# Will this change to a Trainium2 kernel pass its check?

The kernel runs 3 model parts in a row (unet, rnnt, qwen05) on the 8 cores of one Trainium2 chip. It is written with Tile and Bass and kept as a source tree under src/, which a build step joins into one file. The check builds it, runs it in the instruction-level simulator with the race detector on, and compares the outputs with a reference. The source before the change passes.

## The change

~~~diff
--- a/src/unet/attention.py
+++ b/src/unet/attention.py
@@ -1,20 +1,22 @@
 from src.common.matmul import accumulate
 from src.common.shapes import ACT, BF16, D, P
 from src.common.softmax import divided, exponents, turn
-from src.unet.config import HEADS, OWN, ROWS, RUNS, TILES
+from src.unet.config import OWN, ROWS, RUNS, TILES
 class Attention:
     def __init__(self, k, q, k_all, v_all, vec):
         self.k, self.q, self.k_all, self.v_all, self.vec = k, q, k_all, v_all, vec
         self.mix, self.p, self.tot, self.pt = k.sb("mix", [P, TILES, OWN], BF16), {}, {}, {}
-    def scores(self, h):
-        k, (j, half) = self.k, divmod(h, 2)
-        part = slice(half * D, half * D + D)
-        keys = self.k_all[part, :, j * OWN : (j + 1) * OWN].rearrange("p r (i s) -> p i r s", i=RUNS)
-        ps = k.ps("s_ps", [OWN, RUNS, 8, 16], h)
+    def scores(self, j):
+        k, keys = self.k, self.k_all[:, :, j * OWN : (j + 1) * OWN].rearrange("p r (i s) -> p i r s", i=RUNS)
+        ps = [k.ps("s_ps", [OWN, RUNS, 8, 16], half) for half in range(2)]
         for lo, hi in ((0, 4), (4, RUNS)):
-            k.nc.tensor.matmul(ps[:, lo:hi], lhsT=self.q[part, j, :], rhs=keys[:, lo:hi], start=True, stop=True)
-        self.p[h] = k.sb(f"p{h % 3}", [OWN, ROWS], BF16)
-        self.tot[h] = exponents(k, "u", ps[:].rearrange("q i r s -> q (i r s)"), self.p[h][:], h % 3)
+            for half in range(2):
+                part = slice(half * D, half * D + D)
+                k.nc.tensor.matmul(ps[half][:, lo:hi], lhsT=self.q[part, j, :], rhs=keys[part, lo:hi], start=True, stop=True)
+        for half in range(2):
+            h = 2 * j + half
+            self.p[h] = k.sb(f"p{h % 3}", [OWN, ROWS], BF16)
+            self.tot[h] = exponents(k, "u", ps[half][:].rearrange("q i r s -> q (i r s)"), self.p[h][:], h % 3)
     def turned(self, h):
         k = self.k
         k.nc.vector.reciprocal(out=self.tot[h][:], in_=self.tot[h][:])
@@ -35,12 +37,11 @@
             k.nc.tensor.transpose(ps[:], self.pair[:].rearrange("q a d -> q (a d)"), k.consts.ident[:OWN, :OWN])
             k.nc.scalar.activation(out=self.mix[:, j, :], in_=ps[:], func=ACT.Identity, bias=self.vec["b_v"][:, j : j + 1], scale=1.0)
     def run(self):
-        for step in range(HEADS + 2):
-            if step < HEADS:
-                self.scores(step)
-            if 1 <= step <= HEADS:
-                self.turned(step - 1)
-            if step >= 2:
-                self.mixed(step - 2)
+        for j in range(TILES + 1):
+            if j < TILES:
+                self.scores(j)
+            for h in (2 * j - 2, 2 * j - 1) if j else ():
+                self.turned(h)
+                self.mixed(h)
         return self.mix
 
~~~

## Review

Nothing has been printed yet except the change, which pairs the score matmuls of two heads and runs turned and mixed directly after each other. This read asks what the whole of src/unet/attention.py looks like before the change, in particular what turned and mixed allocate and read.

~~~text
$ cat -n src/unet/attention.py | sed -n '1,60p'
1	from src.common.matmul import accumulate
2	from src.common.shapes import ACT, BF16, D, P
3	from src.common.softmax import divided, exponents, turn
4	from src.unet.config import HEADS, OWN, ROWS, RUNS, TILES
5	class Attention:
6	    def __init__(self, k, q, k_all, v_all, vec):
7	        self.k, self.q, self.k_all, self.v_all, self.vec = k, q, k_all, v_all, vec
8	        self.mix, self.p, self.tot, self.pt = k.sb("mix", [P, TILES, OWN], BF16), {}, {}, {}
9	    def scores(self, h):
10	        k, (j, half) = self.k, divmod(h, 2)
11	        part = slice(half * D, half * D + D)
12	        keys = self.k_all[part, :, j * OWN : (j + 1) * OWN].rearrange("p r (i s) -> p i r s", i=RUNS)
13	        ps = k.ps("s_ps", [OWN, RUNS, 8, 16], h)
14	        for lo, hi in ((0, 4), (4, RUNS)):
15	            k.nc.tensor.matmul(ps[:, lo:hi], lhsT=self.q[part, j, :], rhs=keys[:, lo:hi], start=True, stop=True)
16	        self.p[h] = k.sb(f"p{h % 3}", [OWN, ROWS], BF16)
17	        self.tot[h] = exponents(k, "u", ps[:].rearrange("q i r s -> q (i r s)"), self.p[h][:], h % 3)
18	    def turned(self, h):
19	        k = self.k
20	        k.nc.vector.reciprocal(out=self.tot[h][:], in_=self.tot[h][:])
21	        self.pt[h] = k.sb(f"pt{h % 2}", [P, RUNS, OWN], BF16)
22	        turn(k, self.p.pop(h), RUNS, k.ps("pt_ps", [P, RUNS, OWN], h, dtype=BF16), self.pt[h],
23	             k.nc.vector.tensor_copy if h % 2 else k.nc.scalar.copy)
24	    def mixed(self, h):
25	        k, (j, half) = self.k, divmod(h, 2)
26	        ps = k.ps("mix_ps", [OWN, D])
27	        first = accumulate(k.nc, ps[:], ((self.pt[h][:, i, :], self.v_all[:, i, h * D : h * D + D]) for i in range(RUNS)))
28	        if h == 0:
29	            k.stream.window("values", first)
30	        if half == 0:
31	            self.pair = k.sb(f"pair{j % 2}", [OWN, 2, D], BF16)
32	        divided(k, self.pair[:, half, :], ps[:], self.tot.pop(h)[:])
33	        if half:
34	            ps = k.ps("pair_ps", [P, OWN], dtype=BF16)
35	            k.nc.tensor.transpose(ps[:], self.pair[:].rearrange("q a d -> q (a d)"), k.consts.ident[:OWN, :OWN])
36	            k.nc.scalar.activation(out=self.mix[:, j, :], in_=ps[:], func=ACT.Identity, bias=self.vec["b_v"][:, j : j + 1], scale=1.0)
37	    def run(self):
38	        for step in range(HEADS + 2):
39	            if step < HEADS:
40	                self.scores(step)
41	            if 1 <= step <= HEADS:
42	                self.turned(step - 1)
43	            if step >= 2:
44	                self.mixed(step - 2)
45	        return self.mix
~~~

The file shows that p is named by h % 3, and in the changed run the scores of heads 2j and 2j+1 precede turned of head 2j-2, whose p name equals that of head 2j+1; s_ps and pt_ps also carry an index. This grep asks where sb, ps and their names are defined in src.

~~~text
$ grep -rnE 'def (sb|ps|exponents|divided|turn|accumulate|window)\b|s_ps|pt_ps|mix_ps|pair_ps' src
src/qwen/project.py:9:    return column_sums(k, "rms_ps", sq, n)
src/qwen/attention.py:21:        w, ps = h * EACH + i, k.ps("qs_ps", [ROWS, WINDOWS, CORES, RUN], GROUPS * i + g)
src/qwen/attention.py:33:        turn(k, self.p.pop((i, g)), self.h * EACH + i + 1, k.ps("qpt_ps", [P, WINDOWS, ROWS], dtype=BF16), self.pt[i, g],
src/qwen/attention.py:37:        ps, pair = k.ps("qmix_ps", [ROWS, GROUPS, D]), k.sb(f"q_pair{self.h}", [ROWS, GROUPS, D], BF16)
src/banks.py:2:    "x_ps": (6,), "groups_ps": (0, 1, 2, 3), "vec_ps": (7,), "hc_ps": (6,), "trig_ps": (6,), "out_ps": (7,), "warm_ps": (5,),
src/banks.py:4:    "s_ps": (0, 2), "pt_ps": (4, 5), "mix_ps": (6,), "pair_ps": (7,), "o_ps": (0, 1, 2, 3),
src/banks.py:6:    "kv_ps": (5,), "rms_ps": (6, 5), "krot_ps": (6,), "q_ps": (7,), "qrot_ps": (6,),
src/banks.py:7:    "vt_ps": (6,), "qs_ps": (4, 5, 2, 3), "qpt_ps": (6,), "qmix_ps": (7,), "qback_ps": (7,), "qo_ps": (4,),
src/common/output.py:7:    def turn(self, y):
src/common/arena.py:15:    def sb(self, name, shape, dtype=F32, at=None):
src/common/arena.py:18:    def ps(self, name, shape, n=0, dtype=F32):
src/common/stream.py:27:    def window(self, name, gate=None):
src/common/matmul.py:1:def accumulate(nc, out, pairs, last=False):
src/common/groupnorm.py:16:        ps = k.ps("groups_ps", [P, 3, P], j)
src/common/softmax.py:2:def exponents(k, name, scores, p, slot):
src/common/softmax.py:8:def turn(k, p, blocks, ps, out, copy):
src/common/softmax.py:13:def divided(k, out, mixed, tot):
src/common/kernel.py:8:    def sb(self, *args, **kw):
src/common/kernel.py:10:    def ps(self, *args, **kw):
src/unet/attention.py:13:        ps = k.ps("s_ps", [OWN, RUNS, 8, 16], h)
src/unet/attention.py:22:        turn(k, self.p.pop(h), RUNS, k.ps("pt_ps", [P, RUNS, OWN], h, dtype=BF16), self.pt[h],
src/unet/attention.py:26:        ps = k.ps("mix_ps", [OWN, D])
src/unet/attention.py:34:            ps = k.ps("pair_ps", [P, OWN], dtype=BF16)
~~~

The grep showed s_ps on banks 0 and 2, pt_ps on 4 and 5, mix_ps on 6 and pair_ps on 7 in src/banks.py; sb and ps are defined in src/common/arena.py. This read asks how Arena places a tile.

~~~text
$ cat -n src/common/arena.py | sed -n '1,50p'
1	from src.common.shapes import F32, P, nbytes
2	RING = 0, 154368
3	KEEP = 154368, 158528
4	ACTS = 158528, 212480
5	BANK = 2048
6	def lay(start, end, items):
7	    out, at = {}, start
8	    for name, size in items:
9	        out[name], at = at, at + (size + 31) // 32 * 32
10	    assert at <= end, f"plan needs {at - end} bytes more"
11	    return out
12	class Arena:
13	    def __init__(self, sbuf, psum, plan, banks):
14	        self.sbuf, self.psum, self.plan, self.banks = sbuf, psum, plan, banks
15	    def sb(self, name, shape, dtype=F32, at=None):
16	        at = self.plan[name] if at is None else at
17	        return self.sbuf.tile(list(shape), dtype, name=name, tag=name, offset=at)
18	    def ps(self, name, shape, n=0, dtype=F32):
19	        cols, bank = 1, self.banks[name][n % len(self.banks[name])]
20	        for size in shape[1:]:
21	            cols *= size
22	        assert shape[0] <= P and bank * BANK + cols * nbytes(dtype) <= 8 * BANK, name
23	        return self.psum.tile(list(shape), dtype, name=name, tag=f"{name}{bank}", offset=bank * BANK)
~~~

The earlier grep pointed to src/common/softmax.py for exponents, turn and divided. This read asks which engines write and read the p, u and tot tiles there, and how the slot number enters their names.

~~~text
$ cat -n src/common/softmax.py | sed -n '1,40p'
1	from src.common.shapes import ACT, ALU, AX, F32
2	def exponents(k, name, scores, p, slot):
3	    nc, rows = k.nc, scores.shape[0]
4	    low, tot = (k.sb(f"{name}_{n}{slot}", [rows, 1], F32) for n in ("max", "sum"))
5	    nc.vector.tensor_reduce(out=low[:], in_=scores, axis=AX.X, op=ALU.max, negate=True)
6	    nc.scalar.activation(out=p, in_=scores, func=ACT.Exp, bias=low[:], scale=1.0, accum_out=tot[:])
7	    return tot
8	def turn(k, p, blocks, ps, out, copy):
9	    rows = p.shape[0]
10	    for b in range(blocks):
11	        k.nc.tensor.transpose(ps[:, b, :], p[:, b * 128 : b * 128 + 128], k.consts.ident[:rows, :rows])
12	    copy(out[:, :blocks, :], ps[:, :blocks, :])
13	def divided(k, out, mixed, tot):
14	    k.nc.vector.tensor_scalar(out=out, in0=mixed, scalar1=tot, scalar2=None, op0=ALU.mult)
~~~

The softmax file shows u_max and u_sum written by vector and scalar, with the transposes in turn reading p. The name grep did not show where SBUF names such as p0, pt0 and pair0 receive their places. This grep asks which lines of src mention those names in a table of places.

~~~text
$ grep -rnE '"(p[0-2]|pt[01]|pair[01]|mix|u[0-2]?|u_[a-z0-9]+)"' src
src/unet/plan.py:8:    ("p0", 1536), ("p1", 1536), ("p2", 1536), ("pt0", 1152), ("pt1", 1152), ("u_max0", 32), ("u_sum0", 32), ("u_max1", 32), ("u_sum1", 32), ("u_max2", 32), ("u_sum2", 32), ("mix", 960), ("pair0", 256), ("pair1", 256), ("rows0", 1280),
src/unet/plan.py:11:PLAN["mask_f"], PLAN["trig_rows"] = PLAN["mix"], PLAN["q_own"]
src/unet/attention.py:8:        self.mix, self.p, self.tot, self.pt = k.sb("mix", [P, TILES, OWN], BF16), {}, {}, {}
src/unet/attention.py:17:        self.tot[h] = exponents(k, "u", ps[:].rearrange("q i r s -> q (i r s)"), self.p[h][:], h % 3)
~~~

Line 8 of src/unet/plan.py gives one place per p and u_ name. Lines 15 to 17 of src/common/arena.py place a tile at a fixed plan offset with its name as tag, and h % 3 gives p0 and u_sum0 both to head 0 and to head 3, which is scored before turned(0). This grep asks which pages explain the offset argument and the scheduler's order.

~~~text
$ grep -rnE 'offset=N|manual_schedule|stale tile|pool\.tile\(|same tag|tile'"'"'s release|released' docs
(library or docs, not printed)
~~~

The docs grep pointed to line 48 of docs/trainium-docs/programming-models/02-tile.md, which describes overlapping offset tiles. This read asks for the exact rule on when an earlier tile is released.

~~~text
$ cat -n docs/trainium-docs/programming-models/02-tile.md | sed -n '14,68p'
(library or docs, not printed)
~~~

The source lines printed so far do not show whether the instruction order is fixed. This grep asks where src fixes an order by manual_schedule, issue_after, fences or critical sections.

~~~text
$ grep -rnE 'manual_schedule|issue_after|tile_critical|declare_fence|add_dep|priority|schedule\(' src
src/common/section.py:9:        self.guard = k.tc.tile_critical(name=name, done=self.done)
src/common/stream.py:35:        with tc.tile_critical(name="load_" + load.name, done={(sem, 16 * len(load.pieces)): [w]}):
src/common/batch.py:4:    with k.tc.tile_critical(name=name, done={(sem, 16 * len(dmas)): [tile]}):
src/common/order.py:14:    with k.tc.manual_schedule(engines={e.PE, e.Activation, e.DVE, e.SP}):
~~~

The page states at line 48, for tiles placed by offset, that Tile holds a tile's first write back until those tiles that were written before it on the same bytes have had their last use, and the grep pointed to a manual schedule at src/common/order.py line 14. This read asks which engines run under it.

~~~text
$ cat -n src/common/order.py | sed -n '1,30p'
1	from contextlib import contextmanager
2	from concourse import mybir
3	SYNC = mybir.DependencyInfo(mybir.DependencyClass.Sync, mybir.DependencyReason.DATA)
4	QUEUE = mybir.DependencyInfo(mybir.DependencyClass.NoSync, mybir.DependencyReason.SCHED_ONLY)
5	def behind(k, ins, other):
6	    if other is not None:
7	        k.tc.add_manual_dep(ins, other.ins.name, SYNC, reason="held back")
8	def queued(k, ins, other):
9	    if other is not None and not k.by_hand:
10	        k.tc.add_manual_dep(ins, other.ins.name, QUEUE, reason="queued")
11	@contextmanager
12	def by_hand(k):
13	    e = mybir.EngineType
14	    with k.tc.manual_schedule(engines={e.PE, e.Activation, e.DVE, e.SP}):
15	        k.by_hand = True
16	        yield
17	        k.by_hand = False
18	def through(chain):
19	    for _ in chain:
20	        pass
~~~

The file src/common/order.py holds the manual schedule, without showing whether it surrounds the run of unet. This grep asks which files of src use the functions of src/common/order.py and where unet is run.

~~~text
$ grep -rnE 'common\.order|in_order|ordered|behind\(|unet\.(run|first|begin|prepare)|Unet\(' src
src/schedule.py:2:from src.common.order import by_hand, through
src/schedule.py:17:        unet, rnnt, qwen = Unet(k, pid), Rnnt(k, pid), Qwen(k, pid)
src/schedule.py:18:        unet.begin()
src/schedule.py:19:        unet.prepare()
src/schedule.py:20:        unet.first()
src/schedule.py:23:        y0, rows0 = unet.run()
src/common/warm.py:1:from src.common.order import queued
src/common/output.py:2:from src.common.order import behind
src/common/output.py:20:        behind(self.k, engine.dma_start(out=out, in_=self.every[:, :, :, :]).ins, after)
src/common/stream.py:2:from src.common.order import behind
src/common/stream.py:36:            behind(k, tc.active_crit_inst, gate)
src/common/batch.py:1:from src.common.order import queued
src/common/order.py:5:def behind(k, ins, other):
src/unet/qkv.py:4:from src.common.order import queued
~~~

The docs grep pointed to docs/trainium-docs/programming-models/02-tile.md line 184 on the manual schedule. This read asks how listed engines issue there and what the page says of a wait that stands in the written order ahead of its own cause.

~~~text
$ cat -n docs/trainium-docs/programming-models/02-tile.md | sed -n '180,225p'
(library or docs, not printed)
~~~

Line 14 of order.py lists PE, Activation, DVE and SP, and line 206 of the page says of a manual schedule that the kernel has to be written in an order that can run, and that the compile stops where an instruction needs a pool slot which nothing frees except one written behind it on its own engine. The grep pointed to src/schedule.py line 23 for unet.run. This read asks whether that line lies inside by_hand.

~~~text
$ cat -n src/schedule.py | sed -n '1,45p'
1	from src.common.consts import Consts
2	from src.common.order import by_hand, through
3	from src.common.stream import Stream
4	from src.qwen.layer import Qwen
5	from src.qwen.load import loads as qwen_loads
6	from src.rnnt.layer import Rnnt
7	from src.rnnt.load import loads as rnnt_loads
8	from src.unet.layer import Unet
9	from src.unet.load import loads as unet_loads
10	from src.windows import WINDOWS
11	A, B = 0, 1
12	def run(k):
13	    pid = k.nc.partition_id()
14	    k.stream = Stream(k, unet_loads(k.ins) + rnnt_loads(k.ins) + qwen_loads(k.ins), WINDOWS)
15	    with by_hand(k):
16	        k.consts = Consts(k)
17	        unet, rnnt, qwen = Unet(k, pid), Rnnt(k, pid), Qwen(k, pid)
18	        unet.begin()
19	        unet.prepare()
20	        unet.first()
21	        rnnt.prepare()
22	        qwen.prepare()
23	        y0, rows0 = unet.run()
24	        rnnt.begin(y0)
25	        rnnt.steps(0, 2)
26	        rows0.turn(y0)
27	        rows0.send()
28	        through(rnnt.finish(A))
29	        qwen.begin(A, rnnt.y1[A])
30	        projections = qwen.project(0, A)
31	        next(projections), next(projections)
32	        rnnt.steps(2, 4)
33	        through(projections)
34	    through(qwen.attend(0, A))
35	    through(rnnt.finish(B))
36	    qwen.begin(B, rnnt.y1[B])
37	    through(qwen.side(0, B))
38	    through(qwen.feed(0, A))
39	    for rows in rnnt.rows:
40	        rows.send()
41	    through(qwen.side(1, A))
42	    through(qwen.feed(0, B))
43	    through(qwen.side(1, B))
44	    through(qwen.feed(1, A))
45	    rows2 = qwen.result(A)
~~~

Line 23 of src/schedule.py lies inside by_hand at line 15, so the written order of Activation is fixed there; the rule used is that of lines 48 and 206 of the Tile page. The remaining question is whether the build finds the cycle between exp of head 3 and the copy of pt0.

## Verdict

1. The change scores heads 2j and 2j+1 before turned and mixed of heads 2j-2 and 2j-1. Names still turn by h % 3 (p, u_sum), so head 3 takes p0 and u_sum0 while head 0 is unturned. Before, step 3 scored head 3 after turned(0) in step 1 and mixed(0) in step 2.
2. src/common/arena.py line 17 and src/unet/plan.py line 8 give each name one place. For tiles placed by offset, Tile makes a tile's first write wait for the last use of those written before it on the same bytes (02-tile.md line 48), so an overwrite is likely excluded.
3. The cycle: the activation of head 3 (softmax.py line 6) writes p0 and u_sum0. The last use of the old u_sum0 is divided(0) on vector, which needs mix_ps of head 0, whose matmuls read pt0. As h = 0 is even, scalar.copy fills pt0 (attention.py line 23), written after head 3's activation on the same engine.
4. src/schedule.py lines 15 and 23 put unet.run inside by_hand; order.py line 14 lists Activation, so the copy cannot pass. Line 206 of the page asks for a written order that can run; this one likely cannot.
5. s_ps keeps banks 0 and 2 by half, and pt_ps, pt and pair keep their indices.

Forecast: deadlock.

## The check

~~~text
tile_stack_unet_rnnt_qwen05.py: 41 modules, 1220 lines
E   concourse.bass_interp.DeadlockException: Deadlock detected!
E   Tile kv_all0_1887 (needed by I-1889, InstRemoteDMABroadcastHostgenTriggerAnt from src/common/exchange.py:8) is waiting for a slot of tag 'kv_all0' (without tag= or offset=, a tile's tag is its name) of pool 'arena' (bufs=1); live tiles on the bytes of that tag's free slots: x2_575.
E   Tile kv_all1_2632 (needed by I-2634, InstRemoteDMABroadcastHostgenTriggerAnt from src/common/exchange.py:8) is waiting for a slot of tag 'kv_all1' (without tag= or offset=, a tile's tag is its name) of pool 'arena' (bufs=1); live tiles on the bytes of that tag's free slots: v_all_774.
E   Tile w_qwen_gate1_3425 (needed by I-4467, InstRemoteWaitInc from src/common/stream.py:35) is waiting for a slot of tag 'w_qwen_gate1' (without tag= or offset=, a tile's tag is its name) of pool 'arena' (bufs=1); live tiles on the bytes of that tag's free slots: w_rnnt_in_930.
E   Tile h_all0_2391 (needed by I-2393, InstRemoteDMABroadcastHostgenTriggerAnt from src/common/exchange.py:8) is waiting for a slot of tag 'h_all0' (without tag= or offset=, a tile's tag is its name) of pool 'arena' (bufs=1); live tiles on the bytes of that tag's free slots: k_all_772, q_own_844.
E   Tile u_sum0_910 (needed by I-912, InstActivation from src/common/softmax.py:6) is waiting for a slot of tag 'u_sum0' (without tag= or offset=, a tile's tag is its name) of pool 'arena' (bufs=1); all of that tag's slots are held by u_sum0_889.
E   If the tiles on a line above must be live at the same time, raise bufs= for their tag or give some of them another tag.
E   If tiles on the same bytes must be live at the same time, give one of them other bytes, for example with offset= or a larger ring window.
Core 0 deadlocked waiting for tile slot kv_all0_1887 (space=SB, bytes=131072, tag=Some("kv_all0_arena_95")) in I-1889
Core 0 deadlocked waiting for tile slot kv_all1_2632 (space=SB, bytes=131072, tag=Some("kv_all1_arena_95")) in I-2634
Core 0 deadlocked waiting for tile slot w_qwen_gate1_3425 (space=SB, bytes=1089536, tag=Some("w_qwen_gate1_arena_95")) in I-4467
Core 0 deadlocked waiting for tile slot h_all0_2391 (space=SB, bytes=458752, tag=Some("h_all0_arena_95")) in I-2393
Core 0 deadlocked waiting for tile slot u_sum0_910 (space=SB, bytes=4096, tag=Some("u_sum0_arena_95")) in I-912
(cores stuck: [0]; every core's waits and its program are in check.log)
1 failed
~~~

## Finding the cause

The output confirms the stop at the build: u_sum0_910 for I-912 of softmax.py line 6 waits for u_sum0_889. A fourth slot would likely cure that, but line 10 of src/unet/plan.py lays LATE in REST, imported from src/qwen/plan.py. This read asks how large REST is and which names share it.

~~~text
$ cat -n src/qwen/plan.py | sed -n '1,40p'
1	from src.common.arena import ACTS, lay
2	SHARED = ACTS[0], ACTS[0] + 14976
3	REST = SHARED[1], ACTS[1]
4	ITEMS = []
5	for h in range(2):
6	    ITEMS += [(f"{name}{h}", size) for name, size in (
7	        ("q_xa", 896), ("q_xb", 896), ("q_xg", 896), ("q_sq", 448), ("q_v", 128), ("q_y", 128), ("q_t", 128), ("q_h", 448),
8	        ("kv_t", 256), ("kv_b", 128), ("k_cos", 128), ("k_sin", 128), ("kv_send", 128), ("kv_all", 1024), ("v_keys", 512),
9	        ("q_q", 448), ("q_mix", 448), ("q_pair", 256), ("h_all", 3584), ("hid", 2560), ("qp", 1024), ("qpt", 896), ("qw_max0", 32), ("qw_sum0", 32), ("qw_max1", 32), ("qw_sum1", 32), ("gate", 1024), ("rows1", 1280))]
10	ITEMS += [("q_f", 896), ("q_b", 448), ("q_cos", 896), ("q_sin", 896)]
11	PLAN = lay(*SHARED, [(f"{name}{h}", 3584) for h in range(2) for name in ("part", "parts")]) | lay(*REST, ITEMS)
12	for h in range(2):
13	    PLAN[f"q_out{h}"] = PLAN[f"q_h{h}"]
14	    PLAN[f"rows2{h}"] = PLAN[f"h_all{h}"]
15	    PLAN[f"v_flat{h}"] = PLAN[f"q_xg{h}"]
16	    for g in range(2):
17	        PLAN[f"qp{h}0{g}"], PLAN[f"qp{h}1{g}"] = PLAN[f"qp{g}"], PLAN[f"hid{h}"] + 1024 * g
18	PLAN["last_rows"] = PLAN["q_xa0"]
~~~

The output lists other waiting tiles such as kv_all0 and h_all0, whose bytes overlap x2, k_all and q_own of the unet. The rnnt plan may share the range too. This read asks what that plan places and at which range.

~~~text
$ cat -n src/rnnt/plan.py | sed -n '1,40p'
1	from src.common.arena import lay
2	from src.qwen.plan import SHARED
3	FIRST = [("h_init", 160), ("cell", 320), ("hc_rows", 1280), ("y0", 960)]
4	ITEMS = FIRST + [("trail", 640)] + [(f"{n}{b}", size) for b in range(2) for n, size in (("sig", 576), ("tan", 192), ("prod", 192), ("tcell", 192))]
5	ITEMS += [("r_x0", 640), ("r_x1", 640), ("r_xb", 320), ("r_c", 640), ("r_sq", 320), ("r_v", 128), ("r_y", 128), ("r_t", 128), ("r_h", 320), ("r_hid", 640)]
6	ITEMS += [("r_out0", 320), ("r_out1", 320)]
7	PLAN = lay(*SHARED, ITEMS)
8	PLAN["x_twice"] = PLAN["r_x1"]
~~~

The output names tile u_sum0_910 but shows one core and five waits in short. This grep asks which lines of check.log speak of u_sum, p0 or p1, to see what else stands behind the stop.

~~~text
$ grep -rnE 'u_sum|u_max|p0_|p1_|pt0_|softmax\.py' check.log
2:Core 0, ins I-922, InstTensorCopy from src/common/softmax.py:12 deadlocked waiting for instruction I-912, InstActivation from src/common/softmax.py:6 to start in instruction I-922
3:Core 0, ins I-924, InstMatmult from src/common/matmul.py:3 deadlocked waiting for instruction I-922, InstTensorCopy from src/common/softmax.py:12 to complete in instruction I-924
4:Core 0, ins I-925, InstMatmult from src/common/matmul.py:3 deadlocked waiting for instruction I-922, InstTensorCopy from src/common/softmax.py:12 to complete in instruction I-925
6:Core 0, ins I-926, InstMatmult from src/common/matmul.py:3 deadlocked waiting for instruction I-922, InstTensorCopy from src/common/softmax.py:12 to complete in instruction I-926
8:Core 0, ins I-927, InstMatmult from src/common/matmul.py:3 deadlocked waiting for instruction I-922, InstTensorCopy from src/common/softmax.py:12 to complete in instruction I-927
10:Core 0, ins I-928, InstMatmult from src/common/matmul.py:3 deadlocked waiting for instruction I-922, InstTensorCopy from src/common/softmax.py:12 to complete in instruction I-928
12:Core 0, ins I-929, InstMatmult from src/common/matmul.py:3 deadlocked waiting for instruction I-922, InstTensorCopy from src/common/softmax.py:12 to complete in instruction I-929
128:Core 0, ins I-982, InstTensorScalarPtr from src/common/softmax.py:14 deadlocked waiting for instruction I-929, InstMatmult from src/common/matmul.py:3 to complete in instruction I-982
129:Core 0, ins I-983, InstReciprocal from src/unet/attention.py:22 deadlocked waiting for instruction I-982, InstTensorScalarPtr from src/common/softmax.py:14 to start in instruction I-983
130:Core 0, ins I-986, InstMatmult from src/common/softmax.py:11 deadlocked waiting for instruction I-929, InstMatmult from src/common/matmul.py:3 to start in instruction I-986
131:Core 0, ins I-987, InstMatmult from src/common/softmax.py:11 deadlocked waiting for instruction I-986, InstMatmult from src/common/softmax.py:11 to start in instruction I-987
132:Core 0, ins I-988, InstMatmult from src/common/softmax.py:11 deadlocked waiting for instruction I-986, InstMatmult from src/common/softmax.py:11 to start in instruction I-988
133:Core 0, ins I-988, InstMatmult from src/common/softmax.py:11 deadlocked waiting for instruction I-987, InstMatmult from src/common/softmax.py:11 to start in instruction I-988
134:Core 0, ins I-989, InstMatmult from src/common/softmax.py:11 deadlocked waiting for instruction I-988, InstMatmult from src/common/softmax.py:11 to start in instruction I-989
135:Core 0, ins I-989, InstMatmult from src/common/softmax.py:11 deadlocked waiting for instruction I-987, InstMatmult from src/common/softmax.py:11 to start in instruction I-989
136:Core 0, ins I-989, InstMatmult from src/common/softmax.py:11 deadlocked waiting for instruction I-986, InstMatmult from src/common/softmax.py:11 to start in instruction I-989
[cut]
~~~

Line 11 of src/qwen/plan.py lays the qwen ITEMS in the same REST, so a slot appended after rows0 likely meets tiles at the end of ITEMS such as q_cos. This grep asks where src allocates the tiles at both ends of that range: groups, last_rows, q_xa, q_xb, q_f, q_b, q_cos, q_sin.

~~~text
$ grep -rnE 'groups\b|last_rows|q_xa|q_xb|q_xg|"q_f"|"q_b"|q_cos|q_sin' src
src/qwen/layer.py:17:        x, n = self.k.sb(f"q_xa{h}", [P, TILES, OWN], F32), y1.shape[1]
src/qwen/layer.py:31:        self.x[h] = add_attention(k, l, h, self.x[h], attention.mix, f"q_xb{h}")
src/qwen/layer.py:44:    def settle(self, h, name="q_xa", dtype=F32):
src/qwen/feed.py:8:    nc, xg, out = k.nc, k.sb(f"q_xg{h}", [P, TILES, OWN], F32), k.sb(f"q_h{h}", [P, TILES, OWN], BF16)
src/qwen/project.py:34:    f, lo, hi = k.sb("q_f", [P, PER, OWN], F32), slice(0, D), slice(D, P)
src/qwen/project.py:40:    f, b, q = pair_heads(k, ps, factor), k.sb("q_b", [P, PER, OWN], BF16), k.sb(f"q_q{h}", [P, EACH, PER, RUN], BF16)
src/qwen/project.py:43:    rotate(k, ("q_cos", "q_sin"), b[:], trig[:, 2:4], rot, rot_ps[:], q[:].rearrange("p i m s -> p m i s"),
src/qwen/project.py:47:    xg = k.sb(f"q_xg{h}", [P, TILES, OWN], BF16)
src/qwen/plan.py:7:        ("q_xa", 896), ("q_xb", 896), ("q_xg", 896), ("q_sq", 448), ("q_v", 128), ("q_y", 128), ("q_t", 128), ("q_h", 448),
src/qwen/plan.py:10:ITEMS += [("q_f", 896), ("q_b", 448), ("q_cos", 896), ("q_sin", 896)]
src/qwen/plan.py:15:    PLAN[f"v_flat{h}"] = PLAN[f"q_xg{h}"]
src/qwen/plan.py:18:PLAN["last_rows"] = PLAN["q_xa0"]
src/common/output.py:22:        every = self.k.sb("last_rows", [self.own, CORES, self.ch], BF16)
src/common/exchange.py:8:    with k.tc.collective(replica_groups=ALL, shared_outs=[dst], sems=1, stream=stream) as cc:
src/common/groupnorm.py:5:def membership(k, width, groups, size):
src/common/groupnorm.py:6:    member = k.sb("member", [groups, width], BF16)
src/common/groupnorm.py:13:    nc, out = k.nc, k.sb("groups", [P, tiles, 3, P], BF16)
src/common/groupnorm.py:32:def group_scale(k, every, groups, gain, bias, count, eps):
src/common/groupnorm.py:39:            mm = nc.tensor.matmul(ps[:, j], lhsT=groups[:, i, j - i + 1, :], rhs=every[:, :, :, :, i], start=i == near[0], stop=i == near[-1])
src/unet/layer.py:23:        self.groups = group_matrix(self.k, self.member, TILES)
src/unet/layer.py:26:        self.y, sums = first_half(self.k, self.xT, self.every, self.vec, self.groups, self.edges)
src/unet/layer.py:29:        k, vec, groups = self.k, self.vec, self.groups
src/unet/layer.py:30:        x2, sums = second_half(k, self.xT, self.y, self.every, vec, groups, self.edges)
src/unet/layer.py:31:        h, ready = normed(k, x2, share_sums(k, sums, self.own)[0], vec, groups)
src/unet/plan.py:6:    ("groups", 3840), ("gn_sums", 64), ("gn_own", 64), ("gn_all", 512), ("gn_tot", 64), ("gn_a", 32), ("gn_b", 32), ("gn_t", 32), ("cbias", 32),
src/unet/qkv.py:9:def normed(k, x2, every, vec, groups):
src/unet/qkv.py:11:    a, b, first, last = group_scale(k, every, groups, vec["g_at"], vec["b_at"], COUNT, EPS)
src/unet/resnet.py:44:def first_half(k, xT, every, vec, groups, edges):
src/unet/resnet.py:48:    a, b, first, last = group_scale(k, every, groups, vec["g_r1"], vec["b_r1"], COUNT, EPS)
src/unet/resnet.py:62:def second_half(k, xT, y, every, vec, groups, edges):
src/unet/resnet.py:64:    a, b, first, last = group_scale(k, every, groups, vec["g_r2"], vec["b_r2"], COUNT, EPS)
~~~

The same lines leave open what qwen.prepare holds during the attention, as src/schedule.py line 22 places it before unet.run. This grep asks which tiles are made by prepare of the qwen layer.

~~~text
$ grep -rnE 'def |k\.sb\(|load\.' src/qwen/layer.py
9:    def __init__(self, k, pid):
11:        self.tables = load.Tables(k, pid)
13:    def prepare(self):
16:    def begin(self, h, y1):
17:        x, n = self.k.sb(f"q_xa{h}", [P, TILES, OWN], F32), y1.shape[1]
21:    def project(self, l, h):
25:    def attend(self, l, h):
35:    def side(self, l, h):
38:    def feed(self, l, h):
39:        hid = self.k.sb(f"hid{h}", [P, len(UNIT_TILES), TOKENS], BF16)
44:    def settle(self, h, name="q_xa", dtype=F32):
46:    def result(self, h):
~~~

Line 11 of src/qwen/layer.py makes load.Tables, likely from src/qwen/load.py. This read asks which tiles that file writes and whether these are kept for later, as q_cos may be.

~~~text
$ cat -n src/qwen/load.py | sed -n '1,60p'
1	import numpy as np
2	from concourse import bass
3	from src.common.batch import batch
4	from src.common.shapes import ALU, BF16, D, F32, P
5	from src.common.stream import Load, matrix
6	from src.common.vectors import columns, load_rows, rows_of
7	from src.qwen.config import CH, GROUPS, LAYERS, NEVER, PER, RUN, SCALE, TILES, WINDOWS
8	def loads(ins):
9	    out = []
10	    for l in range(LAYERS):
11	        out += [matrix(f"qwen_{name}{l}", ins["qwen05_w_" + name][l]) for name in ("k", "v", "q", "gate", "up", "down")]
12	        w_o = ins["qwen05_w_o"][l].rearrange("(g m d) n -> g d m n", g=GROUPS, m=PER)
13	        out.append(Load(f"qwen_o{l}", TILES, CH, [((slice(g * D, g * D + D), slice(0, TILES), slice(0, CH)), w_o[g]) for g in range(GROUPS)]))
14	    return out
15	def vectors(k):
16	    rows = []
17	    for l in range(LAYERS):
18	        rows += [((name, l), rows_of(k.ins["qwen05_" + name][l])) for name in ("g_a", "b_k", "b_v", "g_m")]
19	        rows.append((("b_q", l), k.ins["qwen05_b_q"][l].rearrange("(g m d) -> m g d", g=GROUPS, m=PER)))
20	    return load_rows(k, "qwen_vec", rows, [k.nc.sync])
21	def trig_rows(k, pid):
22	    rows = k.sb("trig_rows", [WINDOWS * RUN, 2, 4, 32], BF16)
23	    dmas = [(rows[i * RUN : (i + 1) * RUN, n, 0, :], k.ins["qwen05_" + name][bass.ds(pid * RUN + i * P, RUN), :])
24	            for n, name in enumerate(("cos", "sin")) for i in range(WINDOWS)]
25	    return batch(k, "trig_rows", rows, dmas, [k.nc.sync])
26	def trig(k, rows):
27	    nc, own = k.nc, WINDOWS * RUN
28	    nc.vector.tensor_copy(rows[:, :, 1:4, :], rows[:, :, 0:1, :].to_broadcast([own, 2, 3, 32]))
29	    ps = k.ps("trig_ps", [P, 2, own], dtype=BF16)
30	    for n in range(2):
31	        nc.tensor.transpose(ps[:, n, :], rows[:, n].rearrange("t a b -> t (a b)"), k.consts.ident[:own, :own])
32	    out = k.sb("trig", [P, 4, own], BF16)
33	    nc.vector.tensor_copy(out[:, 0:2, :], ps[:])
34	    nc.vector.tensor_scalar(out=out[:, 2:4, :], in0=ps[:], scalar1=SCALE, scalar2=None, op0=ALU.mult)
35	    return out
36	def mask_rows(k, pid):
37	    table = np.where(np.arange(P)[:, None] >= np.arange(P)[None, :], 0.0, NEVER).astype(np.float32)
38	    dram, rows = k.nc.inline_tensor(table, name="qwen_mask"), k.sb("mask_f", [RUN, P], F32)
39	    return batch(k, "qwen_mask", rows, [(rows[:], dram[bass.ds(pid * RUN, RUN), :])], [k.nc.sync])
40	def mask(k, full):
41	    nc, rows = k.nc, k.sb("mask", [RUN, P], BF16)
42	    nc.vector.tensor_copy(rows[:], full[:])
43	    spread = k.sb("spread", [RUN, PER, RUN], BF16)
44	    nc.gpsimd.memset(spread[:], 0.0)
45	    nc.gpsimd.affine_select(out=spread[:], in_=spread[:], pattern=[[0, PER], [-1, RUN]], compare_op=ALU.not_equal, fill=1.0, base=0, channel_multiplier=1)
46	    return rows, spread
47	def rotation(k):
48	    nc, rot = k.nc, k.sb("rot", [P, GROUPS, 2, 32], BF16)
49	    nc.gpsimd.memset(rot[:], 0.0)
50	    for half, base, fill in ((0, -32, -1.0), (1, 0, 1.0)):
51	        view = rot[:, :, half, :]
52	        nc.gpsimd.affine_select(out=view, in_=view, pattern=[[-D, GROUPS], [-1, 32]], compare_op=ALU.not_equal, fill=fill, base=base, channel_multiplier=1)
53	    return rot[:].rearrange("p g h d -> p (g h d)")
54	class Tables:
55	    def __init__(self, k, pid):
56	        self.vec_rows, self.trig_rows, self.mask_rows = vectors(k), trig_rows(k, pid), mask_rows(k, pid)
57	    def prepare(self, k):
58	        self.vec, self.trig, self.rot = columns(k, "qwen_vec", self.vec_rows), trig(k, self.trig_rows), rotation(k)
59	        self.mask, self.spread = mask(k, self.mask_rows)
~~~

The unet layer showed groups handed to normed and not to qkv or Attention, without showing its last reader. This read asks how src/unet/qkv.py reads groups.

~~~text
$ cat -n src/unet/qkv.py | sed -n '1,60p'
1	from src.common.exchange import gather
2	from src.common.groupnorm import group_scale
3	from src.common.matmul import accumulate, project
4	from src.common.order import queued
5	from src.common.shapes import ACT, ALU, BF16, CORES, P
6	from src.common.warm import warm
7	from src.unet.config import CH, CHUNKS, COUNT, EPS, OWN, RUNS, SCALE, TILES
8	WARM = 7
9	def normed(k, x2, every, vec, groups):
10	    nc = k.nc
11	    a, b, first, last = group_scale(k, every, groups, vec["g_at"], vec["b_at"], COUNT, EPS)
12	    k.stream.window("norm3", first)
13	    h = k.sb("h3", [P, TILES, OWN], BF16)
14	    for j in range(TILES):
15	        if j % 2:
16	            nc.scalar.activation(out=h[:, j, :], in_=x2[:, j, :], func=ACT.Identity, scale=a[:, j : j + 1], bias=b[:, j : j + 1])
17	        else:
18	            nc.vector.tensor_scalar(out=h[:, j, :], in0=x2[:, j, :], scalar1=a[:, j : j + 1], scalar2=b[:, j : j + 1], op0=ALU.mult, op1=ALU.add)
19	    return h, warm(k, WARM, last)
20	def keys(k, h, ready, vec, lo, hi, k_own, k_all):
21	    for m in range(lo, hi):
22	        ps = k.ps("qk_ps", [P, OWN], m)
23	        queued(k, project(k.nc, ps[:], k.stream["unet_k"], m, h).ins, ready)
24	        k.nc.scalar.activation(out=k_own[:, m, :], in_=ps[:], func=ACT.Identity, bias=vec["b_k"][:, m : m + 1], scale=1.0)
25	    gather(k, k_all[:, :, lo * OWN : hi * OWN], k_own[:, lo:hi, :].rearrange("p t n -> p (t n)"), "R p f -> S p R f", stream=f"keys{lo}")
26	def values(k, h, n, lo, hi, v_own, v_all):
27	    ps = k.ps("v_ps", [OWN, hi - lo], n)
28	    accumulate(k.nc, ps[:], ((h[:, t, :], k.stream["unet_v"][:, t, lo:hi]) for t in range(TILES)))
29	    k.nc.vector.tensor_copy(v_own[:, lo:hi], ps[:])
30	    gather(k, v_all[:, :, lo:hi], v_own[:, lo:hi], "R (i s) c -> S (R s) i c", stream=f"values{lo}", s=16)
31	def queries(k, h, vec):
32	    q = k.sb("q_own", [P, TILES, OWN], BF16)
33	    for m in range(TILES):
34	        ps = k.ps("qk_ps", [P, OWN], m)
35	        project(k.nc, ps[:], k.stream["unet_q"], m, h)
36	        k.nc.vector.tensor_scalar(out=q[:, m, :], in0=ps[:], scalar1=vec["b_q"][:, m : m + 1], scalar2=SCALE, op0=ALU.add, op1=ALU.mult)
37	    return q
38	def qkv(k, h, ready, vec):
39	    k_own, k_all = k.sb("k_own", [P, TILES, OWN], BF16), k.sb("k_all", [P, CORES, TILES * OWN], BF16)
40	    v_own, v_all = k.sb("v_own", [OWN, CH], BF16), k.sb("v_all", [P, RUNS, CH], BF16)
41	    for n, (lo, hi) in enumerate(CHUNKS):
42	        keys(k, h, ready, vec, lo, hi, k_own, k_all)
43	        values(k, h, n, lo * P, hi * P, v_own, v_all)
44	    return queries(k, h, vec), k_all, v_all
~~~

The lines place q_f, q_b and q_cos in the projections, written after the attention in src/schedule.py, and prepare makes trig, rot, mask and spread instead. This grep asks which range holds the plan of src/common/consts.py, so that bytes appended to LATE stay clear of it.

~~~text
$ grep -rnE 'PLAN|KEEP|ITEMS|lay\(' src/common/consts.py
1:from src.common.arena import KEEP, lay
3:PLAN = lay(*KEEP, [("ident", 256), ("half", 256), ("ones", 256), ("twice", 256), ("b_in", 256), ("warm", 32), ("unet_vec", 272), ("unet_vec_rows", 256), ("rnnt_vec", 256), ("rnnt_vec_rows", 256),
~~~

The same lines show rotate called with q_cos and q_sin in src/qwen/project.py, but not when such tiles are written. This grep asks which lines of src/qwen/project.py allocate SBUF tiles and under which names.

~~~text
$ grep -rnE 'k\.sb\(|def ' src/qwen/project.py
6:def squares_summed(k, h, x, n):
7:    sq = k.sb(f"q_sq{h}", [P, TILES, OWN], BF16)
10:def row_factor(k, h, tot):
11:    v, y, t = (k.sb(f"{n}{h}", [P, OWN], F32) for n in ("q_v", "q_y", "q_t"))
15:def rotate(k, names, x, trig, rot, ps, out, like):
17:    a, b = (k.sb(name, [P, n, OWN], F32) for name in names)
22:def keys_values(k, l, h, ps, factor, vec, trig, rot):
24:    t, b, send = k.sb(f"kv_t{h}", [P, 2, OWN], F32), k.sb(f"kv_b{h}", [P, 1, OWN], BF16), k.sb(f"kv_send{h}", [P, 2, OWN], BF16)
30:    every = k.sb(f"kv_all{h}", [P, CORES, 2 * OWN], BF16)
33:def pair_heads(k, ps, factor):
34:    f, lo, hi = k.sb("q_f", [P, PER, OWN], F32), slice(0, D), slice(D, P)
39:def queries(k, l, h, ps, factor, vec, trig, rot):
40:    f, b, q = pair_heads(k, ps, factor), k.sb("q_b", [P, PER, OWN], BF16), k.sb(f"q_q{h}", [P, EACH, PER, RUN], BF16)
46:def project_half(k, l, h, x, vec, tables):
47:    xg = k.sb(f"q_xg{h}", [P, TILES, OWN], BF16)
~~~

The consts plan lies in KEEP, outside REST, and q_f, q_b and q_cos are made in the projection functions of src/qwen/project.py, which src/schedule.py calls after the attention. The question for this run is whether a fourth slot for p, u_max and u_sum, placed behind rows0, lets the written order of Activation run and keeps the values right.

The message names u_sum0_910, needed by the activation I-912 of softmax.py line 6, waiting for the slot held by u_sum0_889. The changed run scores heads 2j and 2j+1 before it turns and mixes 2j-2 and 2j-1, so four heads are live, while the names turn by h % 3. Head 3 therefore asks for u_sum0 and p0 of head 0. That u_sum0 is free after divided(0), which needs the mix matmuls (I-924 to I-929), which wait for the copy I-922 of pt0. I-922 waits for I-912 to start, as by_hand fixes the Activation order. check.log prints these waits. The lines of the change that set it off are the two-head scores(j) with the names h % 3 and the new run loop.

~~~diff
--- a/src/unet/attention.py
+++ b/src/unet/attention.py
@@ -15,8 +15,8 @@
                 k.nc.tensor.matmul(ps[half][:, lo:hi], lhsT=self.q[part, j, :], rhs=keys[part, lo:hi], start=True, stop=True)
         for half in range(2):
             h = 2 * j + half
-            self.p[h] = k.sb(f"p{h % 3}", [OWN, ROWS], BF16)
-            self.tot[h] = exponents(k, "u", ps[half][:].rearrange("q i r s -> q (i r s)"), self.p[h][:], h % 3)
+            self.p[h] = k.sb(f"p{h % 4}", [OWN, ROWS], BF16)
+            self.tot[h] = exponents(k, "u", ps[half][:].rearrange("q i r s -> q (i r s)"), self.p[h][:], h % 4)
     def turned(self, h):
         k = self.k
         k.nc.vector.reciprocal(out=self.tot[h][:], in_=self.tot[h][:])
--- a/src/unet/plan.py
+++ b/src/unet/plan.py
@@ -6,6 +6,7 @@
     ("groups", 3840), ("gn_sums", 64), ("gn_own", 64), ("gn_all", 512), ("gn_tot", 64), ("gn_a", 32), ("gn_b", 32), ("gn_t", 32), ("cbias", 32),
     ("x2", 1920), ("h3", 960), ("k_own", 960), ("v_own", 1280), ("q_own", 960), ("k_all", 7680), ("v_all", 7680),
     ("p0", 1536), ("p1", 1536), ("p2", 1536), ("pt0", 1152), ("pt1", 1152), ("u_max0", 32), ("u_sum0", 32), ("u_max1", 32), ("u_sum1", 32), ("u_max2", 32), ("u_sum2", 32), ("mix", 960), ("pair0", 256), ("pair1", 256), ("rows0", 1280),
+    ("p3", 1536), ("u_max3", 32), ("u_sum3", 32),
 ]
 PLAN = lay(SHARED[0] + sum(size for _, size in FIRST), SHARED[1], EARLY) | lay(*REST, LATE)
 PLAN["mask_f"], PLAN["trig_rows"] = PLAN["mix"], PLAN["q_own"]
~~~

The kernel likely builds, as head 3 takes p3 and u_sum3 while head 4 takes p0 and u_sum0 only after divided(0) is written. The 1600 bytes appended after rows0 likely fit in REST, and q_f, q_b and q_cos, on those bytes, are written later. The check likely passes.

~~~text
tile_stack_unet_rnnt_qwen05.py: 41 modules, 1221 lines
Relative error of output 0 in the simulator: 2.867e-03
Relative error of output 1 in the simulator: 3.722e-03
Relative error of output 2 in the simulator: 4.186e-03
1 passed
~~~

The fix was run again with one part left out at a time (lines of the changed kernel):
- src/unet/attention.py:18: needed; without it: E   concourse.bass_interp.DeadlockException: Deadlock detected!
- src/unet/plan.py:9: needed; without it: E   KeyError: 'p3'

## Why

The change scores heads 2j and 2j+1 in src/unet/attention.py before it turns and mixes heads 2j-2 and 2j-1, yet p, u_max and u_sum still rotate by h % 3. Head 3's activation (I-912) therefore asks for u_sum0, held by head 0 until divided(0). That needs the mix matmuls, which wait for the scalar copy of pt0 (I-922), written behind I-912 on Activation, whose order by_hand fixes. The build stopped on this cycle. With all three names at h % 4 and a fourth set in src/unet/plan.py, the check passed; of the three the message names u_sum0 alone, and no run changed it by itself.

In the source before and in the passing version, divided of a u_sum name's former head was written before that name's next activation; in the failed one, head 3's activation was written before divided(0).

Read before the verdict: src/unet/attention.py:1-60, src/common/arena.py:1-50, src/common/softmax.py:1-40, docs/trainium-docs/programming-models/02-tile.md:14-68, src/common/order.py:1-30, docs/trainium-docs/programming-models/02-tile.md:180-225, src/schedule.py:1-45.
